# Will this change to a Trainium2 kernel pass its check?

The kernel runs 3 model parts in a row (bertl, mixerl, mpt1b) on the 8 cores of one Trainium2 chip. It is written with Tile and Bass and kept as a source tree under src/, which a build step joins into one file. The check builds it, runs it in the instruction-level simulator with the race detector on, and compares the outputs with a reference. The source before the change passes.

## The change

~~~diff
--- a/src/common/exchange.py
+++ b/src/common/exchange.py
@@ -1,36 +1,22 @@
 from contextlib import nullcontext
-from concourse import mybir
-from src.common.routes import ARMS, engines_from, rank_of, route
-from src.common.tokens import CORES, GROUP, OWN
-POOL = mybir.EngineType.Pool
+from src.common.tokens import GROUP
 RING = 16
-def _in_order(k):
-    return k.tc.issue_after(k.last_send) if k.last_send is not None else nullcontext()
 def _sems(k):
     return RING if k.last_send is None else 2
-def _send(k, dst, src, stream, last, **word):
+def _send(k, dst, src, stream, **word):
+    order = nullcontext()
+    if k.last_send is not None:
+        k.tc.hold_ready_signals(GROUP, k.last_send, stream=stream)
+        order = k.tc.issue_after(k.last_send)
     with k.tc.collective(replica_groups=GROUP, shared_outs=[dst], sems=_sems(k), stream=stream) as cc:
         arrived, read = cc.sems[:2]
-        with _in_order(k):
+        with order:
             inc = cc.remote_dma_broadcast_einops(dst, src, remote_sem=arrived, local_sem=read, **word)
         k.last_send = cc.last_trigger.ins
         cc.wait_inc(arrived, inc, acquire=[dst])
-        cc.wait_inc(read, k.nc.gpsimd.remote_dma_broadcast_local_sem_inc, acquire_for_writing=[src], block_collective=last)
-def to_owners(k, dst, src, pattern, stream="main", last=False, **sizes):
-    _send(k, dst, src, stream, last, rearrange=pattern, sizes=sizes or None)
-def to_all(k, dst, src, pattern="R p f -> S p R f", stream="main", last=False, **sizes):
-    _send(k, dst, src, stream, last, repeat=pattern, sizes=sizes or None)
-def to_first(k, every, mine, stream, last=False):
-    with k.tc.collective(replica_groups=GROUP, shared_outs=[every], sems=2, stream=stream, alternate_barrier_sems=True) as cc:
-        arrived, read = cc.sems
-        tiles = every.shape[1]
-        for arm in k.tc.SwitchCoreId([POOL], n=ARMS):
-            r = rank_of(arm)
-            pid, routing_id, mask = route(arm, 0)
-            for i in range(tiles):
-                there, here = every[r * OWN : (r + 1) * OWN, i, :], mine[i * OWN : (i + 1) * OWN, :]
-                cc.remote_dma(there, here, remote_sem=arrived, pid=pid, routing_id=routing_id, dma_engine_mask=mask, local_sem=read)
-            cc.wait_inc(read, tiles * mask.bit_count(), acquire_for_writing=[mine], block_collective=last)
-            if r == 0:
-                cc.wait_inc(arrived, tiles * sum(engines_from(arm, x) for x in range(CORES)), acquire=[every])
+        cc.wait_inc(read, k.nc.gpsimd.remote_dma_broadcast_local_sem_inc, acquire_for_writing=[src])
+def to_owners(k, dst, src, pattern, stream="main", **sizes):
+    _send(k, dst, src, stream, rearrange=pattern, sizes=sizes or None)
+def to_all(k, dst, src, pattern="R p f -> S p R f", stream="main", **sizes):
+    _send(k, dst, src, stream, repeat=pattern, sizes=sizes or None)
 
--- a/src/common/outputs.py
+++ b/src/common/outputs.py
@@ -1,5 +1,5 @@
 from concourse import mybir
-from src.common.exchange import to_all, to_first
+from src.common.exchange import to_all
 from src.common.routes import ARMS, rank_of
 from src.common.tokens import OWN, P
 SP = mybir.EngineType.SP
@@ -14,7 +14,4 @@
 def gather_out(k, every, mine, out, runs, stream="out"):
     to_all(k, every, mine, "R (i q) c -> S (R q) i c", stream=stream, q=OWN)
     store(k, every, out, runs)
-def send_out(k, every, mine, out, runs, stream="out"):
-    to_first(k, every, mine, stream, last=True)
-    store(k, every, out, runs)
 
--- a/src/common/routes.py
+++ b/src/common/routes.py
@@ -1,13 +1,5 @@
-from concourse.replica_groups import get_dma_mask_from_physical, logical_to_physical_core_id
 from src.common.tokens import CORES
 ARMS = 128
 def rank_of(arm):
     return arm.logical % CORES
-def physical(arm, rank):
-    return logical_to_physical_core_id(arm.logical - rank_of(arm) + rank)
-def route(arm, rank):
-    to = physical(arm, rank)
-    return to % CORES, arm.pa.rid, get_dma_mask_from_physical(physical(arm, rank_of(arm)), to)
-def engines_from(arm, rank):
-    return get_dma_mask_from_physical(physical(arm, rank), physical(arm, rank_of(arm))).bit_count()
 
--- a/src/mpt1b/mlp.py
+++ b/src/mpt1b/mlp.py
@@ -2,7 +2,7 @@
 from src.common.exchange import to_owners
 from src.common.ffn import down_piece, up_unit
 from src.common.mm import chain
-from src.common.outputs import send_out
+from src.common.outputs import gather_out
 from src.common.weave import Done, Need, Step, mm
 from src.mpt1b.config import CHUNKS, HIDDEN_TILES, K_STEPS, ROWS, WIDTH
 from src.mpt1b.loads import Parts
@@ -18,7 +18,7 @@
     for c in range(CHUNKS):
         for t in range(2):
             yield down_piece(k, w_down, lambda j: hid[:, j, t, :], HIDDEN_TILES, c * WIDTH, part[:, c, t, :], "vs"[t])
-        to_owners(k, rcv[:, c, :, :], part[:, c, :, :], "R (S q) i c -> S (R q) i c", stream=f"rs{c % 3}", last=True, q=16)
+        to_owners(k, rcv[:, c, :, :], part[:, c, :, :], "R (S q) i c -> S (R q) i c", stream=f"rs{c % 3}", q=16)
         yield Done(f"p{c}", 2.6, 1.5)
 def finish(k):
     for c in range(CHUNKS):
@@ -28,5 +28,5 @@
         at = c * WIDTH % 1024
         k.nc.vector.tensor_tensor(out=y2, in0=ps[:ROWS, :], in1=k["y1_crit"][:ROWS, at : at + WIDTH], op=mybir.AluOpType.add)
         yield Step(pe=mm(2, WIDTH), v=0.7)
-        send_out(k, k.buf("y2_all", c), y2, k.outs[2][:, c * WIDTH : (c + 1) * WIDTH], ((2, 0, 1),), stream="y2")
+        gather_out(k, k.buf("y2_all", c), y2, k.outs[2][:, c * WIDTH : (c + 1) * WIDTH], ((2, 0, 1),), stream=f"y2{c % 2}")
 
~~~

## Review

The diff drops block_collective and alternate_barrier_sems, adds hold_ready_signals, and moves the y2 output from to_first on stream y2 to to_all on streams y20 and y21. Starting from those names, which lines of src/ use them, to_owners, to_all, last_send, or the y2_all buffer?

~~~text
$ grep -rnE 'hold_ready_signals|block_collective|alternate_barrier|last_send|y2_all|y2|send_out|gather_out|to_all\(|to_owners\(|to_first|stream' src
src/mpt1b/norm.py:15:    to_all(k, every.rearrange("p r j t -> p r (j t)"), n3T.rearrange("p j t -> p (j t)"), stream="n3")
src/mpt1b/mlp.py:5:from src.common.outputs import send_out
src/mpt1b/mlp.py:21:        to_owners(k, rcv[:, c, :, :], part[:, c, :, :], "R (S q) i c -> S (R q) i c", stream=f"rs{c % 3}", last=True, q=16)
src/mpt1b/mlp.py:26:        ps, y2 = k.banks.single(), k.buf("y2", c)
src/mpt1b/mlp.py:29:        k.nc.vector.tensor_tensor(out=y2, in0=ps[:ROWS, :], in1=k["y1_crit"][:ROWS, at : at + WIDTH], op=mybir.AluOpType.add)
src/mpt1b/mlp.py:31:        send_out(k, k.buf("y2_all", c), y2, k.outs[2][:, c * WIDTH : (c + 1) * WIDTH], ((2, 0, 1),), stream="y2")
src/mpt1b/plan.py:12:    "y2": Buf((ROWS, WIDTH), "p.down", "end", slots=CHUNKS),
src/mpt1b/plan.py:13:    "y2_all": Buf((128, 2, WIDTH), "p.up", "end", slots=CHUNKS),
src/mpt1b/loads.py:1:from src.common.stream import Load
src/mpt1b/loads.py:8:            k.stream.add([Load(t[:, j, a : a + 1024], view[:, x * steps + j, a : a + 1024]) for a in range(0, n, 1024)])
src/bertl/mix.py:4:    to_owners(k, dst, k[f"mix{seg}"].rearrange("p i h e -> p i (h e)"), "R (S q) i f -> S (i q) R f", i=5)
src/bertl/inputs.py:2:from src.common.stream import Load, issue
src/bertl/ffn.py:16:    to_owners(k, rcv[:, a:z, :], part[:, a:z, :], "R (S q) i c -> S (R q) i c", stream=f"rs{n % 3}", q=OWN)
src/bertl/loads.py:5:from src.common.stream import Load, by_partition, by_rows, issue
src/bertl/oproj.py:44:    to_all(k, every.rearrange("p r j t -> p r (j t)"), x1T.rearrange("p j t -> p (j t)"), stream=f"x1_{n % 2}")
src/schedule.py:3:from src.common.outputs import gather_out
src/schedule.py:32:        gather_out(k, every[:, 2 * n : 2 * n + 2, :], k["y0_first"][32 * n : 32 * n + 32, :], y0, ((2, row, step),))
src/schedule.py:37:    gather_out(k, k.buf("y0_all_rest"), k["y0_rest"], y0, ((4, 768, 1),))
src/schedule.py:39:    gather_out(k, k.buf("y1_all_crit"), k["y1_crit"], y1, ((2, 1, 2),))
src/schedule.py:41:    gather_out(k, k.buf("y1_all_rest"), k["y1_rest"][32:, :], y1, ((2, 0, 2), (2, 512, 1)))
src/common/outputs.py:2:from src.common.exchange import to_all, to_first
src/common/outputs.py:14:def gather_out(k, every, mine, out, runs, stream="out"):
src/common/outputs.py:15:    to_all(k, every, mine, "R (i q) c -> S (R q) i c", stream=stream, q=OWN)
src/common/outputs.py:17:def send_out(k, every, mine, out, runs, stream="out"):
src/common/outputs.py:18:    to_first(k, every, mine, stream, last=True)
src/common/rows.py:1:from src.common.stream import Load
src/common/rows.py:5:        k.stream.add([Load(t[:parts, :], v[:].partition_broadcast(parts))])
src/common/columns.py:2:from src.common.stream import Load, issue
src/common/exchange.py:8:    return k.tc.issue_after(k.last_send) if k.last_send is not None else nullcontext()
src/common/exchange.py:10:    return RING if k.last_send is None else 2
src/common/exchange.py:11:def _send(k, dst, src, stream, last, **word):
src/common/exchange.py:12:    with k.tc.collective(replica_groups=GROUP, shared_outs=[dst], sems=_sems(k), stream=stream) as cc:
src/common/exchange.py:16:        k.last_send = cc.last_trigger.ins
src/common/exchange.py:18:        cc.wait_inc(read, k.nc.gpsimd.remote_dma_broadcast_local_sem_inc, acquire_for_writing=[src], block_collective=last)
src/common/exchange.py:19:def to_owners(k, dst, src, pattern, stream="main", last=False, **sizes):
src/common/exchange.py:20:    _send(k, dst, src, stream, last, rearrange=pattern, sizes=sizes or None)
src/common/exchange.py:21:def to_all(k, dst, src, pattern="R p f -> S p R f", stream="main", last=False, **sizes):
src/common/exchange.py:22:    _send(k, dst, src, stream, last, repeat=pattern, sizes=sizes or None)
src/common/exchange.py:23:def to_first(k, every, mine, stream, last=False):
src/common/exchange.py:24:    with k.tc.collective(replica_groups=GROUP, shared_outs=[every], sems=2, stream=stream, alternate_barrier_sems=True) as cc:
(54 lines in all)
~~~

The grep listed 40 of 54 matches: gather_out also sits in src/schedule.py:32-41 on the default stream, y2 and y2_all are declared at src/mpt1b/plan.py:12-13, and hold_ready_signals had no printed use. Following schedule.py's gather_out calls: where do the outputs sends stand?

~~~text
$ cat -n src/schedule.py | sed -n '1,60p'
1	from concourse import mybir
2	from src.bertl import ffn as bffn, loads as bloads, norm_m, oproj, qkv, scores, softmax
3	from src.common.outputs import gather_out
4	from src.common.warm import Warmer
5	from src.common.weave import Done, Idle, Need, Weaver
6	from src.mixerl import channel_ffn, channel_norm, fold, loads as mloads, token_mix, token_norm
7	from src.mpt1b import fold as pfold, loads as ploads, mlp, norm as pnorm
8	ENGINES = {mybir.EngineType.PE, mybir.EngineType.Activation, mybir.EngineType.DVE, mybir.EngineType.SP}
9	def spine(k):
10	    yield from norm_m.first(k)
11	    yield from token_norm.lane(k)
12	    yield from token_mix.lane(k)
13	    yield from channel_norm.lane(k)
14	def tail(k):
15	    yield from channel_ffn.finish(k, "crit")
16	    yield from pnorm.lane(k)
17	def side_work(k):
18	    yield Need("x1_0")
19	    yield Idle("v")
20	    yield mloads.prepare(k)
21	    yield Idle("v")
22	    yield fold.fold(k)
23	def late_loads(k):
24	    yield Need("x1_3")
25	    ploads.load(k, "w_pdown", "mpt1b_w_down")
26	def outputs(k):
27	    y0, y1 = k.outs[0], k.outs[1]
28	    pieces = (("hx_sent", 0, 1, 2), ("m_crit_sent", 1, 0, 2), ("m_crit_sent", 2, 512, 1))
29	    for event, n, row, step in pieces:
30	        yield Need(event)
31	        every = k.keep("y0_all_first", k.buf("y0_all_first")) if n == 0 else k["y0_all_first"]
32	        gather_out(k, every[:, 2 * n : 2 * n + 2, :], k["y0_first"][32 * n : 32 * n + 32, :], y0, ((2, row, step),))
33	        yield Done("y0_out", 0, 2.9)
34	    yield Need("y0_rest")
35	    yield Need("n3_sent")
36	    yield Need("m_rest_sent")
37	    gather_out(k, k.buf("y0_all_rest"), k["y0_rest"], y0, ((4, 768, 1),))
38	    yield Done("y0_rest_out", 0, 5.7)
39	    gather_out(k, k.buf("y1_all_crit"), k["y1_crit"], y1, ((2, 1, 2),))
40	    yield Need("y1_rest")
41	    gather_out(k, k.buf("y1_all_rest"), k["y1_rest"][32:, :], y1, ((2, 0, 2), (2, 512, 1)))
42	    yield Done("y1_out", 0, 8.5)
43	def run(k):
44	    with k.tc.manual_schedule(engines=ENGINES):
45	        bloads.load_early(k)
46	        k.warmer = Warmer(k)
47	        k.warmer.emit(9)
48	        bloads.load_late(k)
49	        mloads.load_up(k)
50	        ploads.load(k, "w_pup", "mpt1b_w_up")
51	        bloads.load_rows_late(k)
52	        mloads.load_rest(k)
53	        Weaver(k.warmer).run([
54	            spine(k), tail(k), norm_m.rest(k), channel_ffn.finish(k, "rest"), outputs(k), mlp.finish(k), late_loads(k),
55	            oproj.lane(k, 0), softmax.lane(k), scores.lane(k), oproj.lane(k, 1), channel_ffn.lane(k, "crit"),
56	            channel_norm.residual(k), side_work(k), pfold.lane(k), bffn.lane_first(k), qkv.lane(k), bffn.lane_rest(k),
57	            channel_ffn.lane(k, "rest"), mlp.lane(k),
58	        ])
~~~

The first grep placed the y2 and y2_all declarations at src/mpt1b/plan.py:12-13, with slots equal to CHUNKS. Following those two names: which buffers of this file name p.down or p.up, and what shape and slot count does each have?

~~~text
$ cat -n src/mpt1b/plan.py | sed -n '1,40p'
1	from src.common.arena import Buf
2	from src.mpt1b.config import CHUNKS, ROWS, WIDTH
3	BUFFERS = {
4	    **{f"w_pup{n}": Buf((128, 4, 1024), "load", "end" if n < 2 else "mffn") for n in range(4)},
5	    **{f"w_pdown{n}": Buf((128, 2, 2048), "ffn5", "end") for n in range(4)},
6	    "n3": Buf((ROWS, 1024), "mffn", "mffn"),
7	    "n3T": Buf((128, 8, ROWS), "mffn", "p.up"),
8	    "n3_all": Buf((128, 8, 8, ROWS), "chan", "p.down"),
9	    "hid3T": Buf((128, 8, 2, 128), "p.up", "p.down"),
10	    "part3": Buf((128, CHUNKS, 2, WIDTH), "p.down", "end"),
11	    "rcv3": Buf((128, CHUNKS, 2, WIDTH), "mffn", "end"),
12	    "y2": Buf((ROWS, WIDTH), "p.down", "end", slots=CHUNKS),
13	    "y2_all": Buf((128, 2, WIDTH), "p.up", "end", slots=CHUNKS),
14	}
~~~

No printed line of src/ calls hold_ready_signals, which the diff introduces with block_collective's removal. In lib/concourse, where are hold_ready_signals, block_collective, alternate_barrier_sems and issue_after defined and used?

~~~text
$ grep -rnE 'hold_ready_signals|block_collective|alternate_barrier_sems|def issue_after|def collective|ready_signal' lib/concourse
(library or docs, not printed)
~~~

The three results answered: outputs sends stand in src/schedule.py:31-41, y2 and y2_all are declared from p.down and p.up to end, and lib/concourse/tile.py documents block_collective near 607-806. The first 40 matches did not show hold_ready_signals. In lib/concourse/tile.py from line 607, what happens to a slot's next ready signal when the local wait executes nothing?

~~~text
$ cat -n lib/concourse/tile.py | sed -n '600,679p'
(library or docs, not printed)
~~~

Lines 607-679 answered: once a local_sem slot has a wait_inc that Pool does not execute, no further send is to use that slot, and a slot's last wait must execute because the next run resets descriptor rings. Hazards: read counts on reused slots, a ring reset, and held ready signals blocking Pool. Which of these does wait_inc in lib/concourse/tile.py around 740-806 settle by the next ready signal?

~~~text
$ cat -n lib/concourse/tile.py | sed -n '734,812p'
(library or docs, not printed)
~~~

Lines 734-806 answered: a marker on a slot (not a kept semaphore) without block_collective executes nothing itself, but the next ready signal traced on the same slot or token waits for the count, settled slots excepted; the kernel end was not shown. In lib/concourse/tile.py, where is hold_ready_signals defined, and which lines settle collective slots or semaphores at kernel end?

~~~text
$ grep -rnE 'hold_ready_signals|held_ready|_hold_ready|def settled?|_drain|end of (the )?kernel|kernel.s end|def __exit__|clear_sem|_ready_signals|sem_clear|never waited' lib/concourse/tile.py
(library or docs, not printed)
~~~

The grep answered that hold_ready_signals is defined at lib/concourse/tile.py:2233; it did not show which line settles slots at kernel end. Following the call the diff adds: what does hold_ready_signals make the next ready signal of a stream wait for, and can that wait block Pool behind a peer?

~~~text
$ cat -n lib/concourse/tile.py | sed -n '2205,2284p'
(library or docs, not printed)
~~~

Lines 2233-2263 answered: the gate is a Pool nop, issue order only behind an earlier-traced send, carrying the stream's token; blocking behind a peer was not fully shown. The diff now stores y2_all from a broadcast rather than to_first; in src/common/outputs.py, which ranks' queues store it, and onto which rows?

~~~text
$ cat -n src/common/outputs.py | sed -n '1,20p'
1	from concourse import mybir
2	from src.common.exchange import to_all, to_first
3	from src.common.routes import ARMS, rank_of
4	from src.common.tokens import OWN, P
5	SP = mybir.EngineType.SP
6	def store(k, every, out, runs):
7	    for arm in k.tc.SwitchCoreId([SP], n=ARMS):
8	        if rank_of(arm) == 0:
9	            at = 0
10	            for tiles, row, step in runs:
11	                rows = out[row : row + (tiles * P - 1) * step + 1 : step, :]
12	                k.nc.sync.dma_start(out=rows.rearrange("(i p) d -> p i d", p=P), in_=every[:, at : at + tiles, :])
13	                at += tiles
14	def gather_out(k, every, mine, out, runs, stream="out"):
15	    to_all(k, every, mine, "R (i q) c -> S (R q) i c", stream=stream, q=OWN)
16	    store(k, every, out, runs)
17	def send_out(k, every, mine, out, runs, stream="out"):
18	    to_first(k, every, mine, stream, last=True)
19	    store(k, every, out, runs)
~~~

Lines 6-13 answered: rank 0's SP alone stores, so the other ranks have no printed reader of y2_all that waits for arrivals. The names p.up, p.down and end stand at src/mpt1b/plan.py:12-13: does src/plan.py fix their order?

~~~text
$ cat -n src/plan.py | sed -n '1,60p'
1	from src.bertl.plan import BUFFERS as BERTL
2	from src.common.arena import F32, Buf
3	from src.common.consts import WIDE
4	from src.mixerl.plan import BUFFERS as MIXERL
5	from src.mpt1b.plan import BUFFERS as MPT1B
6	MOMENTS = ("load", "proj", "att", "oproj", "ffn", "ffn5", "norm", "tok", "chan", "mffn", "p.up", "p.down", "end")
7	SHARED = {
8	    "eye": Buf((128, 128), "load", "end"),
9	    "picks": Buf((128, 2 * WIDE), "load", "end"),
10	    "ones": Buf((1, 128), "load", "end"),
11	    "eye_ones": Buf((81, 80), "load", "end"),
12	    "minus_half": Buf((128, 1), "load", "end", F32),
13	    "bn_stats": Buf((128, 2, 6), "load", "end", F32, slots=4),
14	    "bn_mv": Buf((128, 4), "load", "end", F32, slots=4),
15	}
16	BUFFERS = {**SHARED, **BERTL, **MIXERL, **MPT1B}
~~~

Lines 6-16 answered the order of moments, with p.up and p.down before end, but showed no output buffer that neighbours y2_all. With block_collective gone from the rs and y2 sends, no printed line waits on their read slots at kernel end. Which lines in lib/concourse settle or check collective counts when the kernel ends or runs again?

~~~text
$ grep -rnE 'next run|kernel ends|kernel'"'"'s end|end of the kernel|end of kernel|kernel exit|before the kernel (ends|finishes)|outstanding (sends|collective)|final drain|last wait must' lib/concourse
(library or docs, not printed)
~~~

The grep pointed to lib/concourse/open_sends.py:714, which words a path to the function's next run, and back to lib/concourse/tile.py:661-665; no line of tile.py that settles slots at kernel end was shown. With block_collective dropped from the last rs and y2 sends, does lib/concourse/open_sends.py:640-719 refuse an unexecuted final wait, or only report it?

~~~text
$ cat -n lib/concourse/open_sends.py | sed -n '640,719p'
(library or docs, not printed)
~~~

Lines 640-719 answered: open_sends.py refuses a ring reset that may come under unfinished sends; they did not show whether a missing final wait matters at kernel end. Reset under sends, slot reuse and Pool blocking are weighed from printed text; arena placement and kernel end remain open.

## Verdict

1. The change replaces to_first (rank 0 only) by to_all for y2, on streams y20 and y21; it drops the executed read waits on the rs and y2 sends, and holds ready signals behind the previous send.
2. Pool blocking: tile.py:2233-2263 adds a nop behind an earlier-traced send, issue order only. Each ready signal then follows the preceding chained send, and edges read run forward in trace order, so a cycle between cores is unlikely.
3. Read counts on reused slots: block_collective gave an executed wait before, where last was set. By tile.py:612-618 and 761-764 the next ready signal on that slot or token waits for the announced count, settled slots excepted, which guards a later send.
4. Ring reset: for sends counted on a local_sem slot, tile.py:655-665 demands an executed wait ahead of a REBASE, and the slot's last wait must execute for the next run's sake; SwitchCoreId itself adds no REBASE, and Bacc's refusal leaves the next run's out. A refusal is unlikely; other branches that send were not searched for.
5. Values: outputs.py:14-16 lays the rows out as (R q) i c, as the removed loop did on rank 0, and now on every core; store uses rank 0's SP only (lines 7-12).
6. Memory: plan.py:12-13 and the moments in src/plan.py:6 are unchanged. The arena's placement and its neighbours were not read, so this stays open.
7. The weightiest risk is the kernel end, where ranks other than 0 have no printed reader of y2_all and the last read counts have no printed executed wait. No printed line closes it; it is likely harmless in one run.

Forecast: passes.

## The check

~~~text
tile_stack_bertl_mixerl_mpt1b.py: 47 modules, 1185 lines
Relative error of output 0 in the simulator: 3.813e-03
Relative error of output 1 in the simulator: 5.069e-03
Relative error of output 2 in the simulator: 5.803e-03
1 passed
~~~

## What the pass rests on

The run passed with output 2 at a relative error of 5.803e-03, so the kernel end did no harm in this run. For the arrival of y2 at rank 0 the change now rests on wait_inc in _send. Where does lib/concourse define remote_wait_inc?

~~~text
$ grep -rnE 'def remote_wait_inc|acquire_for_writing' lib/concourse/bass.py
(library or docs, not printed)
~~~

The grep answered that remote_wait_inc is defined at lib/concourse/bass.py:848; it printed no treatment of the buffers. Reading on from that line: does a marker that names a buffer in acquire_for_writing, and none in acquire, still leave reads unordered?

~~~text
$ cat -n lib/concourse/bass.py | sed -n '848,915p'
(library or docs, not printed)
~~~

Lines 848-853 answered only in part: remote_wait_inc calls _before_a_wait on each context with slots and then passes its arguments on to the parent class; whether reads stay unordered was not shown. The docstring read at lib/concourse/tile.py:739-744 says acquire orders reads and writes, acquire_for_writing later writes. Does the y2 store fail when the arrival marker orders writes alone?

The changed y2 path takes its arrival order from wait_inc(arrived, inc, acquire=[dst]) in _send, where to_first had its own wait for rank 0. It guards the sync dma_start at src/common/outputs.py:12, which reads y2_all on rank 0. With acquire_for_writing in its place for the y2 streams, the count is still announced and slots are reused as before, but the store no longer waits for the peers' bytes. It should likely read y2_all too early on rank 0, as a bad read of bytes not yet written through that tensor.

~~~diff
--- a/src/common/exchange.py
+++ b/src/common/exchange.py
@@ -13,7 +13,8 @@
         with order:
             inc = cc.remote_dma_broadcast_einops(dst, src, remote_sem=arrived, local_sem=read, **word)
         k.last_send = cc.last_trigger.ins
-        cc.wait_inc(arrived, inc, acquire=[dst])
+        guard = {"acquire_for_writing": [dst]} if stream.startswith("y2") else {"acquire": [dst]}
+        cc.wait_inc(arrived, inc, **guard)
         cc.wait_inc(read, k.nc.gpsimd.remote_dma_broadcast_local_sem_inc, acquire_for_writing=[src])
 def to_owners(k, dst, src, pattern, stream="main", **sizes):
     _send(k, dst, src, stream, rearrange=pattern, sizes=sizes or None)
~~~

The build should go through; on rank 0, worker 1, the run should likely stop at the store of src/common/outputs.py:12 with an uninitialized or potentially conflicting read of y2_all, or else the race detector should report a data race there.

~~~text
tile_stack_bertl_mixerl_mpt1b.py: 47 modules, 1186 lines
E   concourse.bass_interp.WorkerRaceCondition: Worker process crashed during simulation: 1 (exit code 1)
E   Worker 1 raised bass_rust.RaceCondition: Multi-core race on y2_all_143_2253: prior op issued by core 0, current op issued by core 0 (detected on core 0)
E   READ(y2_all_143_2253) without proper synchronization with prior op WRITE(y2_all_143_2253) that updates collective_6_88 to 50, but this READ only waited on collective_6_88 >= 48. The current op is SDMA packets on HWDGE queue of SP (qSPDynamicHW) engines 0,1,2,3,4,5,6,7,8,9,10,11,12,13,14,15 (#79 on engine 0).
E   Prior Instruction I-2258 :  PL RemoteDMABroadcastHostgenTriggerAnt wait:S[monotonic_244]>=R[Pool_monotonic_244_cnt] out=[dt.bfloat16@y2_all_143_2253_set:[[1024, 128], [1, 1024]]] in=[dt.bfloat16@y2_142_2243_set:[[512, 32], [1, 512]]] contiguous_bytes=1024 remote_sem=107 remote_sem_name=collective_6_88 local_sem_update=SyncUpdate(sync_type='semaphore', id=108, ant_name='collective_7_88', update_mode='sem-add-imm', update_value=16, update_reg=None) src_stride_d=0 src_stride_i=4194304 src_stride_j=262144 dst_stride_s=4194304 dst_stride_i=1024 dst_stride_j=262144 dim_i=2 dim_j=16 dst_shared=False cce=0 cce_dtype=0 replica_group_size=8 port_peer_only=False  layer=timed_kernel
E   Current Instruction I-2262 :  SP DMACopy wait:S[PE_88]>=959 out=[dt.bfloat16@out_2_set:[[2048, 128], [262144, 2], [1, 512]]] in=[dt.bfloat16@y2_all_143_2253_set:[[1024, 128], [512, 2], [1, 512]]] queue=qSPDynamicHW mode=Copy oob_is_err=True cce_op=AluOpType.bypass single_packet=False ant_dge_precooked=True  update:S[DMAHW2_88]+=16 layer=timed_kernel
E   Prior WRITE AP: PhysicalAccessPattern(ap=[[1024, 16], [512, 2], [1, 512]], offset=0, dtype=dt.bfloat16, dynamic_ap_info=None, memref='y2_all_143_2253', memsetref='y2_all_143_2253_set', shape_register=None, bass_ap=None)
E   Current READ AP: PhysicalAccessPattern(ap=[[1024, 128], [512, 2], [1, 512]], offset=0, dtype=dt.bfloat16, dynamic_ap_info=None, memref='y2_all_143_2253', memsetref='y2_all_143_2253_set', shape_register=None, bass_ap=None)
E   Shadow view of prior WRITE:1791
E   Shadow view of current READ:237
E   Prior Instruction Traceback:
E     File "test_sim_stack_bertl_mixerl_mpt1b.py", line 1161, in test_tile_stack_bertl_mixerl_mpt1b
E       _rtest()
E     File "test_sim_stack_bertl_mixerl_mpt1b.py", line 867, in test_tile_stack_bertl_mixerl_mpt1b
E       _ret = tile_stack_bertl_mixerl_mpt1b_kernel(tc, ins, outs)
E     File "src/main.py:10, in tile_stack_bertl_mixerl_mpt1b_kernel
E       schedule__run(k)
E     File "src/schedule.py:53, in schedule__run
E       common_weave__Weaver(k.warmer).run([
E     File "src/common/weave.py:66, in run
E       elif not self.step(lane):
E     File "src/common/weave.py:37, in step
E       op = next(lane.work)
E     File "src/mpt1b/mlp.py:31, in mpt1b_mlp__finish
E       common_outputs__gather_out(k, k.buf("y2_all", c), y2, k.outs[2][:, c * mpt1b_config__WIDTH : (c + 1) * mpt1b_config__WIDTH], ((2, 0, 1),), stream=f"y2{c % 2}")
E     File "src/common/outputs.py:15, in common_outputs__gather_out
E       common_exchange__to_all(k, every, mine, "R (i q) c -> S (R q) i c", stream=stream, q=common_tokens__OWN)
E     File "src/common/exchange.py:22, in common_exchange__to_all
E       common_exchange___send(k, dst, src, stream, repeat=pattern, sizes=sizes or None)
E     File "src/common/exchange.py:14, in common_exchange___send
E       inc = cc.remote_dma_broadcast_einops(dst, src, remote_sem=arrived, local_sem=read, **word)
E     File "concourse/tile.py", line 989, in remote_dma_broadcast_einops
E     File "concourse/bass.py", line 830, in remote_dma_broadcast_einops
E   Current Instruction Traceback:
E     File "test_sim_stack_bertl_mixerl_mpt1b.py", line 1161, in test_tile_stack_bertl_mixerl_mpt1b
E       _rtest()
E     File "test_sim_stack_bertl_mixerl_mpt1b.py", line 867, in test_tile_stack_bertl_mixerl_mpt1b
E       _ret = tile_stack_bertl_mixerl_mpt1b_kernel(tc, ins, outs)
E     File "src/main.py:10, in tile_stack_bertl_mixerl_mpt1b_kernel
...
E       common_outputs__store(k, every, out, runs)
E     File "src/common/outputs.py:12, in common_outputs__store
E       k.nc.sync.dma_start(out=rows.rearrange("(i p) d -> p i d", p=common_tokens__P), in_=every[:, at : at + tiles, :])
E   caused by RuntimeError: in instruction I-2262: OpDebugInfo(OpDebugInfoData { op_name: None, tensorizer_id: None, filename: Some("tile_stack_bertl_mixerl_mpt1b.py"), lineno: Some(367), bass_funcname: Some("common_outputs__store"), kernel_name: Some("test_tile_stack_bertl_mixerl_mpt1b:timed_kernel"), 
1 failed
~~~

## Why

In the changed kernel, _send in src/common/exchange.py announces the arrivals of y2_all with acquire=[dst], and the SP store at src/common/outputs.py:12 reads y2_all; that check passed. With acquire_for_writing in its place for the y2 streams, worker 1 raised RaceCondition at that store: the read had waited only for collective_6_88 >= 48, while the broadcast's write updates it to 50. That run bears out the arrival order alone, which to_first in the source before the change also declared, by acquire=[every]. The runs do not isolate hold_ready_signals or the removal of block_collective and alternate_barrier_sems. In these runs, the store of y2_all on rank 0 held where the arrival marker named y2_all in acquire, and failed where the marker named it in acquire_for_writing alone.

Read before the verdict: src/schedule.py:1-60, src/mpt1b/plan.py:1-40, lib/concourse/tile.py:600-679, lib/concourse/tile.py:734-812, lib/concourse/tile.py:2205-2284, src/common/outputs.py:1-20, src/plan.py:1-60, lib/concourse/open_sends.py:640-719.
